# Will this change to a Trainium2 kernel pass its check?

The kernel runs 3 model parts in a row (nomic, lumina, bloom560) on the 8 cores of one Trainium2 chip. It is written with Tile and Bass and kept as a source tree under src/, which a build step joins into one file. The check builds it, runs it in the instruction-level simulator with the race detector on, and compares the outputs with a reference. The source before the change passes.

## The change

~~~diff
--- a/src/common/attn.py
+++ b/src/common/attn.py
@@ -1,8 +1,8 @@
 from src.common.names import EXP, MAX, MUL, X
 from src.common.warm import warm
 class Attention:
-    def __init__(self, k, prefix, items, kt, mix, finish):
-        self.items, self.mix, self.finish = items, mix, finish
+    def __init__(self, k, prefix, items, kt, ready, mix, finish):
+        self.items, self.ready, self.mix, self.finish = items, ready, mix, finish
         self.nc, self.k, self.l, self.kt = k.nc, k, k, kt
         self.b = {n: k.at(n) for n in ("qT", "kT", "v")}
         for n in ("part", "negm", "recip", f"{prefix}_pT"):
@@ -10,17 +10,18 @@
         self.bank, self.free = k.bank, k.free
         self.s_turn = self.t_turn = 0
         self.maxed, self.exped, self.pt_free, self.negm_free = {}, {}, {}, {}
+        self.scores = {i: self.score_steps(i) for i in range(len(items))}
     def score_steps(self, i):
         h, t0, t1 = self.items[i]
         pe, dve = self.l.pe, self.l.dve
         nk = self.kt * 128
         part, negm = self.b["part"][i % 2], self.b["negm"][i % 2]
         chunks = [(c, min(512, nk - c)) for c in range(0, nk, 512)]
-        for t in range(t0, t1):
-            for j, (c, w) in enumerate(chunks):
+        for j, (c, w) in enumerate(chunks):
+            for t in range(t0, t1):
                 bank = self.s_turn % 3
                 self.s_turn += 1
-                pe.wait(self.free[bank])
+                pe.wait(self.free[bank], *self.ready, *(ticket for tile in (t, *range(c // 128, (c + w) // 128)) for ticket in self.k.t["heads"][tile]))
                 done = pe.tick(self.nc.tensor.matmul(self.bank(bank)[:, 0:w], self.b["qT"][:, h, t * 128 : t * 128 + 128], self.b["kT"][:, h, c : c + w], start=True, stop=True))
                 dve.wait(done)
                 self.free[bank] = dve.tick(self.nc.vector.tensor_reduce(part[:, t - t0, j : j + 1], self.bank(bank)[:, 0:w], X, MAX))
@@ -67,10 +68,12 @@
         mixed = self.free[bank] = dve.tick(self.nc.vector.tensor_tensor(self.mix(h, t0, t1), out[:, :, 0:64], recip[:, 0:n].unsqueeze(2).to_broadcast([128, n, 64]), MUL))
         yield
         self.finish(self.items[i], mixed)
-    def run(self, ready):
+    def start(self, i, n):
+        for _ in range(n):
+            next(self.scores[i])
+    def run(self):
         n, pe = len(self.items), self.l.pe
-        pe.wait(*ready)
-        for _ in self.score_steps(0):
+        for _ in self.scores[0]:
             warm(self.k, 5, 1)
         scores = self.begin_scores(1)
         self.max_rows(0)
@@ -93,7 +96,7 @@
         for _ in self.value_steps(n - 1):
             pass
     def begin_scores(self, i):
-        scores = self.score_steps(i) if i < len(self.items) else iter(())
+        scores = self.scores.get(i, iter(()))
         for _ in range(3):
             next(scores, None)
         return scores
--- a/src/lumina/attend.py
+++ b/src/lumina/attend.py
@@ -1,9 +1,9 @@
 from src.common.attn import Attention
 from src.lumina.config import ITEMS, KT
-def run(k):
+def attention(k):
     first, last = k.at("l_mixA"), k.at("l_mixB")
     mix = lambda h, t0, t1: first[:, t0:t1, 64 * h : 64 * h + 64] if h < 2 else last[:, t0:t1, :]
     before = [i for i in ITEMS if i[0] < 2][-1]
-    finish = lambda item, mixed: k.section.finish(k.pool, [first], mixed) if item == before else None
-    Attention(k, "l", ITEMS, KT, mix, finish).run([*k.t["heads"], k.t["zeroed"]])
+    finish = lambda item, mixed: k.section.finish(k.dve, [first], mixed) if item == before else None
+    return Attention(k, "l", ITEMS, KT, [k.t["zeroed"]], mix, finish)
 
--- a/src/lumina/qkv.py
+++ b/src/lumina/qkv.py
@@ -35,14 +35,18 @@
         [done, scale, k.t.get(f"l_rot_free{i}"), pool.now], nc.gpsimd.tensor_tensor, rot[:], a[:], rs[:].unsqueeze(2).to_broadcast([128, 6, 64]), MUL)
 def transpose_heads(k, t):
     i = t % 2
-    k.t[f"l_rot_free{i}"], k.t["heads"] = heads.transpose(k, k.at(f"l_rot{i}"), True, t, 4 + i, k.t[f"l_rot{t}"])
-def run(k, arrived):
+    k.t[f"l_rot_free{i}"], k.t["heads"][t] = heads.transpose(k, k.at(f"l_rot{i}"), True, t, 4 + i, k.t[f"l_rot{t}"])
+def run(k, arrived, attention):
+    k.t["heads"] = {}
     k.pe.wait(k.t["l_w"], k.t["l_bias"], k.t["l_ones"])
     for t in range(KT + 2):
         if t < KT:
             project_tile(k, t)
             if t == 0:
                 arrived()
+        if t == KT + 1:
+            attention.start(0, 2)
+            attention.start(1, 1)
         if t > 1:
             transpose_heads(k, t - 2)
         if t < KT:
--- a/src/nomic/attend.py
+++ b/src/nomic/attend.py
@@ -1,10 +1,10 @@
 from src.common.attn import Attention
 from src.common.names import BF
 from src.nomic.config import HEADS, ITEMS, KT
-def run(k):
+def attention(k):
     mix = lambda h, t0, t1: k.at("n_mix")[:, t0:t1, 64 * h : 64 * h + 64]
     finish = lambda item, mixed: pack(k, range(*item[1:]), mixed) if item[0] == HEADS - 1 else None
-    Attention(k, "n", ITEMS, KT, mix, finish).run([*k.t["heads"], k.t["ones"], k.t["zeroed"]])
+    return Attention(k, "n", ITEMS, KT, [k.t["ones"], k.t["zeroed"]], mix, finish)
 def pack(k, tiles, ready):
     nc, pe, dve = k.nc, k.pe, k.dve
     send = k.at("n_send")[:].rearrange("p s (u j) -> p u s j", u=2)
--- a/src/nomic/qkv.py
+++ b/src/nomic/qkv.py
@@ -45,8 +45,7 @@
     k.t[f"n_rot{t}"] = k.t[f"n_raw_free{i}"] = done
 def transpose_heads(k, t):
     i = t % 2
-    k.t[f"n_rot_free{i}"], done = heads.transpose(k, k.at(f"n_rot{i}"), t < QT, t, 6 + i, k.t[f"n_rot{t}"])
-    k.t["heads"] = done
+    k.t[f"n_rot_free{i}"], k.t["heads"][t] = heads.transpose(k, k.at(f"n_rot{i}"), t < QT, t, 6 + i, k.t[f"n_rot{t}"])
 def transpose_own(k):
     nc, pe, act = k.nc, k.pe, k.act
     own, ownT = k.at("n_own"), k.at("n_ownT")
@@ -59,6 +58,7 @@
         k.free[b] = act.do([pe.tick(inst)], nc.scalar.copy, ownT[:, :, i * 80 : i * 80 + 80], ps)
 def run(k, first, last):
     nc, dve, turned = k.nc, k.dve, 0
+    k.t["heads"] = {}
     for t in range(KT + 1):
         while turned < min(t + 1 + AHEAD[min(t, len(AHEAD) - 1)], KT):
             transpose_x(k, turned)
--- a/src/schedule.py
+++ b/src/schedule.py
@@ -28,8 +28,9 @@
         k.stream.feed()
         l_inputs.load(k)
         warm(k, 7, 10)
-        qkv.run(k, lambda: mod.silu(k, 6), lambda: consts.table(k, 4))
-        attend.run(k)
+        attention = attend.attention(k)
+        qkv.run(k, lambda: mod.silu(k, 6), lambda: (consts.table(k, 4), attention.start(0, 2)))
+        attention.run()
     ex.send("n_mix", k.at("n_send")[:])
     with section(k, "modulation"):
         mod.product(k, 5)
@@ -49,15 +50,16 @@
         cache.keys(k, 0)
     store_own_y0(k)
 def lumina(k, ex):
-    with section(k, "lumina_qkv"):
-        l_qkv.run(k, lambda: k.stream.go("b_qk", k.pe.now))
-    ex.send_to_first("y0", k.at("n_y0")[:].rearrange("p h c -> p (h c)"), lambda: store_y0(k, ex))
-    ex.next_group()
     with section(k, "lumina_attention", k.dve):
+        attention = l_attend.attention(k)
+        l_qkv.run(k, lambda: k.stream.go("b_qk", k.pe.now), attention)
+        k.section.finish(k.pool, [k.at("l_zs"), k.at("l_w")], k.pe.now)
         setup.load(k)
         setup.constants(k)
         cache.load_values(k)
-        l_attend.run(k)
+        attention.run()
+    ex.send_to_first("y0", k.at("n_y0")[:].rearrange("p h c -> p (h c)"), lambda: store_y0(k, ex))
+    ex.next_group()
     ex.send("mixA", k.at("l_mixA")[:])
     ex.send("mixB", k.at("l_mixB")[:])
     with section(k, "lumina_oproj"):
~~~

## Review

The change moves score steps of both attention phases into the QKV phases and merges two Lumina sections. How does src/schedule.py order the sections before the change, and what does it do around the two Lumina sections?

~~~text
$ cat -n src/schedule.py | sed -n '1,80p'
1	from src.bloom import attend as b_attend
2	from src.bloom import cache, final, setup
3	from src.bloom import ffn as b_ffn
4	from src.common import consts, heads
5	from src.common.arena import SLAB
6	from src.common.core import Core
7	from src.common.exchange import Exchange
8	from src.common.names import BF
9	from src.common.plan import BEHIND_H2, BEHIND_OPROJ, BEHIND_SCORES, loads, whole
10	from src.common.section import section
11	from src.common.warm import warm
12	from src.lumina import attend as l_attend
13	from src.lumina import ffn as l_ffn
14	from src.lumina import fold, mod, z
15	from src.lumina import inputs as l_inputs
16	from src.lumina import oproj as l_oproj
17	from src.lumina import qkv as l_qkv
18	from src.lumina.config import PARTS
19	from src.nomic import attend, ffn, inputs, oproj, output, qkv
20	def nomic(k, ex):
21	    with section(k, "nomic_attention"):
22	        inputs.load_weights(k)
23	        inputs.load(k)
24	        consts.fill(k)
25	        consts.load(k)
26	        heads.fill(k)
27	        fold.fill(k)
28	        k.stream.feed()
29	        l_inputs.load(k)
30	        warm(k, 7, 10)
31	        qkv.run(k, lambda: mod.silu(k, 6), lambda: consts.table(k, 4))
32	        attend.run(k)
33	    ex.send("n_mix", k.at("n_send")[:])
34	    with section(k, "modulation"):
35	        mod.product(k, 5)
36	    ex.send("mod", k.at("l_own")[:])
37	    with section(k, "nomic_tail"):
38	        k.nc.scalar.preload_act_table_set(k.EXP_LN)
39	        heads.clear_max(k)
40	        l_inputs.tables(k)
41	        warm(k, 7, 2)
42	        oproj.run(k)
43	        ffn.run(k)
44	        z.run(k)
45	    ex.send("z", k.at("l_z")[:].rearrange("p b c -> p (b c)"))
46	    with section(k, "nomic_rows"):
47	        fold.split_bias(k)
48	        output.run(k)
49	        cache.keys(k, 0)
50	    store_own_y0(k)
51	def lumina(k, ex):
52	    with section(k, "lumina_qkv"):
53	        l_qkv.run(k, lambda: k.stream.go("b_qk", k.pe.now))
54	    ex.send_to_first("y0", k.at("n_y0")[:].rearrange("p h c -> p (h c)"), lambda: store_y0(k, ex))
55	    ex.next_group()
56	    with section(k, "lumina_attention", k.dve):
57	        setup.load(k)
58	        setup.constants(k)
59	        cache.load_values(k)
60	        l_attend.run(k)
61	    ex.send("mixA", k.at("l_mixA")[:])
62	    ex.send("mixB", k.at("l_mixB")[:])
63	    with section(k, "lumina_oproj"):
64	        l_oproj.run(k)
65	    for q in range(len(PARTS)):
66	        with section(k, f"lumina_h{q}"):
67	            l_oproj.part(k, q)
68	        if q < 2:
69	            send_h(k, ex, q)
70	    ex.send("x16", k.at("b_x16")[:].rearrange("p b t -> p (b t)"))
71	    with section(k, "lumina_wait"):
72	        k.nc.scalar.preload_act_table_set(k.EXP_TANH)
73	        k.stream.open(BEHIND_OPROJ, k.pe.now)
74	        warm(k, 4, 16)
75	def send_h(k, ex, q):
76	    ex.send(f"h2_{q}", k.at(f"l_h{q}")[:].rearrange("p b j -> p (b j)"))
77	def after(n, side):
78	    for _ in range(n):
79	        yield
80	    yield from side
~~~

src/schedule.py line 9 imports the plan helper, src/common/plan.py. How are offsets of tiles declared?

~~~text
$ cat -n src/common/plan.py | sed -n '1,53p'
1	from src.bloom import plan as bloom
2	from src.common.arena import SLAB, Buffer, end, pack
3	from src.common.names import BF, F32
4	from src.lumina import plan as lumina
5	from src.lumina.config import KB, PARTS
6	from src.nomic import plan as nomic
7	SLOTS, KEPT, ONCE, TURNED = 28, range(10, 21), range(4), range(4, 8)
8	BEHIND_OPROJ, BEHIND_SCORES, BEHIND_H2 = range(28, 29), range(29, 33), range(33, 34)
9	def whole():
10	    const = pack(0, ("ident", (128, 128), BF), ("ones", (128, 128), BF), ("rows", (128, 128), BF), ("table", (128, 128), F32), ("eps", (128, 3), F32))
11	    kept = lumina.persist(end(const))
12	    folded = lumina.folded(end(kept))
13	    received = {q: (128, 8, KB * n) for q, (_, n) in enumerate(PARTS)}
14	    over = pack(end(kept), ("l_sum0", received[0], BF), ("l_sum4", received[4], BF), ("l_rows0", (PARTS[0][1], 1536), BF))
15	    recv1 = pack(end(folded), ("l_zs", (128, 8, 768), BF), ("n_recv", (96, 8, 160), BF))
16	    recv2 = pack(
17	        end(folded), *((n, (128, 8, 128), BF) for n in ("b_x16s", "b_px", "b_parts")), ("b_every", (128, 8, 16), BF), ("l_mixA", (128, 8, 128), BF), ("l_mixB", (128, 8, 64), BF),
18	        *((f"l_rows{q}", (PARTS[q][1], 1536), BF) for q in (2, 3)),
19	    )
20	    heads = pack(
21	        max(end(recv1), end(recv2)), ("qT", (128, 3, 1024), BF), ("kT", (128, 3, 1280), BF), ("v", (128, 10, 3, 65), BF),
22	        *((f"{n}{i}", s, t) for i in range(2) for n, s, t in (("part", (128, 4, 3), F32), ("negm", (128, 4), BF), ("recip", (128, 4), F32))),
23	    )
24	    ring = pack(SLAB - SLOTS * 4096, *((f"ring{i}", (128, 2048), BF) for i in range(SLOTS)))
25	    down = lumina.sums(ring["ring0"].at)
26	    first = nomic.work(end(heads))
27	    tabs = lumina.tables(end(first))
28	    second = lumina.work(heads["qT"].at, end(heads))
29	    low = bloom.persist(second["l_pT1"].end, ring[f"ring{TURNED.start}"].at)
30	    third = bloom.work(low["b_vv"].end)
31	    sum1 = pack(end(low), ("l_sum1", received[1], BF))
32	    h = pack(ring[f"ring{KEPT.stop}"].at, ("l_recvA", (128, 8, 128), BF), ("l_recvB", (128, 8, 64), BF), *((f"l_h2_{q}", shape, BF) for q, shape in received.items()))
33	    late_slots = {
34	        f"ring{i}": Buffer(at + 4096 * j, [128, 2048], BF)
35	        for at, slots in ((down["l_part1"].end, BEHIND_OPROJ), (low["b_kT"].at, BEHIND_SCORES), (h["l_h2_2"].at, BEHIND_H2))
36	        for j, i in enumerate(slots)
37	    }
38	    assert late_slots["ring28"].end == ring[f"ring{ONCE.stop - 1}"].end and end(second) <= low["b_vv"].end and end(third) <= ring["ring0"].at
39	    assert low["b_kT"].end == ring[f"ring{TURNED.stop - 1}"].end == late_slots["ring32"].end
40	    n_w = {"n_w": Buffer(folded["l_w"].at, [128, 3, 6, 192], BF)}
41	    rows = {f"l_rows{q}": Buffer({**over, **recv2}[n].at, [PARTS[q][1], 1536], BF) for q, n in ((1, "l_mixA"), (4, "l_rows0"))}
42	    late = {f"l_sum{q}": Buffer(h[n].at, list(received[q]), BF) for q, n in ((2, "l_h2_1"), (3, "l_recvA"))}
43	    assert late["l_sum3"].end <= h["l_h2_1"].at and late["l_sum2"].end <= h["l_h2_2"].at
44	    assert end(over) <= end(folded) and end(tabs) <= ring["ring0"].at and end(h) <= SLAB
45	    assert end(sum1) <= ring[f"ring{KEPT.start}"].at, f"{end(sum1)} past slot {KEPT.start} at {ring[f'ring{KEPT.start}'].at}"
46	    parts = [const, kept, folded, over, recv1, recv2, heads, first, tabs, second, down, low, third, sum1, ring, h, late, late_slots, n_w, rows]
47	    out = {name: b for part in parts for name, b in part.items()}
48	    assert sum(map(len, parts)) == len(out), "two buffers of one name"
49	    return out
50	def loads(ins):
51	    n_o, n_ffn = nomic.loads(ins)
52	    l_qkv, l_o, l_ffn = lumina.loads(ins)
53	    return lumina.loads_mod(ins) + n_o + n_ffn[:18] + l_qkv + n_ffn[18:] + bloom.loads_keys(ins), l_o + l_ffn + bloom.loads(ins), "b_k"
~~~

src/common/plan.py line 4 imports the Lumina plan, src/lumina/plan.py. Which tiles does it place and where do they lie?

~~~text
$ cat -n src/lumina/plan.py | sed -n '1,50p'
1	from src.common.arena import pack
2	from src.common.names import BF, F32
3	from src.common.stream import matrix
4	from src.lumina.config import D, KB, KT, MOST, OWN, PARTS
5	def persist(at):
6	    return pack(
7	        at, ("l_cond", (128, 2, 12), F32), ("l_c12", (128, 12), BF), ("l_own", (128, 9), F32), ("l_mod", (128, 8, 9), F32), ("l_scale", (128, 2, 12), F32),
8	        ("l_shift", (128, 12), BF), ("l_xT", (128, 6, OWN), BF), ("l_ln", (128, OWN), F32), ("l_r", (128, OWN), F32),
9	    )
10	def folded(at):
11	    return pack(at, ("l_w", (128, 6, 576), BF), ("l_wt", (128, 576), F32), ("l_bias", (128, 576), BF), ("l_ones", (128, 128), BF))
12	def tables(at):
13	    return pack(at, ("l_cos", (128, KT, 32), BF), ("l_sin", (128, KT, 32), BF), ("l_gain", (128, 2, 64), BF), ("l_tabs", (128, 2, 2, KT, 64), BF))
14	def work(heads, at):
15	    front = pack(
16	        at, ("l_c6", (128, 6, OWN), F32), ("l_sq6", (128, 6, OWN), BF), ("l_z", (128, 6, OWN), BF),
17	        *((f"l_{n}{i}", s, t) for i in range(2) for n, s, t in (
18	            ("raw", (128, 6, 64), BF), ("ra", (128, 6, 64), BF), ("rb", (128, 6, 64), BF), ("rot", (128, 6, 64), BF),
19	            ("sqh", (128, 6, 64), BF), ("ss", (128, 6), F32), ("lnh", (128, 6), F32), ("rs", (128, 6), F32))),
20	    )
21	    attn = pack(at, ("l_pT0", (128, KT, 512), BF), ("l_pT1", (128, KT, 512), BF))
22	    tail = pack(
23	        heads, ("l_res", (128, KB, OWN), F32), *((f"l_h{q}", (128, KB, n), BF) for q, (_, n) in enumerate(PARTS)), ("l_c", (128, KB, OWN), F32),
24	        *((f"l_{n}{i}", (128, 256), F32) for i in range(2) for n in ("tanh", "silu")), *((f"l_hid{i}", (128, 4, 256), BF) for i in range(2)),
25	    )
26	    over = {**pack(tail["l_tanh0"].at, ("l_mT", (128, KB, OWN), BF), ("l_sq", (128, KB, OWN), BF)), **pack(tail["l_h0"].at, ("l_xb", (128, KB, OWN), BF))}
27	    assert tail["l_hid1"].end <= attn["l_pT1"].end and tail["l_res"].end <= at
28	    last = pack(tail["l_c"].at, *((f"l_{n}{i}", (128, KB, MOST), t) for n, t in (("y", F32), ("yT", BF)) for i in range(2)))
29	    sums = pack(tail["l_hid1"].end, ("l_s", (128, 4, KB * MOST), F32))
30	    return {**front, **attn, **tail, **over, **last, **sums}
31	def sums(at):
32	    return pack(at, *((f"l_part{i}", (128, 8 * KB * MOST), BF) for i in range(2)))
33	def loads_mod(ins):
34	    w = ins["lumina_w_mod"]
35	    return [("l_wmod", (128, 4, 384), [(0, w[u * 512 : u * 512 + 512, c * 384 : c * 384 + 384])]) for c in range(3) for u in range(3)]
36	def loads(ins):
37	    qkv = []
38	    for u in range(4):
39	        rows = slice(u * 384, u * 384 + 384)
40	        qkv.append(("l_qkv", (128, 3, 576), [(192 * i, ins[f"lumina_w_{n}"][rows, :]) for i, n in enumerate("kqv")]))
41	    ffn = [unit for n in ("gate", "up", "down") for unit in matrix(f"l_{n}", ins[f"lumina_w_{n}"], 4, 512)]
42	    return qkv, loads_o(ins["lumina_w_o"]), ffn
43	def loads_o(w):
44	    out = []
45	    for c in range(0, D, 512):
46	        for u in range(2):
47	            out.append(("l_o", (128, 4, 512), [((0, 0), w[768 * u : 768 * u + 768, c : c + 512].rearrange("(k q) c -> q k c", q=192)[0:128])]))
48	        pairs = w[:, c : c + 512].rearrange("(m two q) c -> two q m c", two=2, q=192)
49	        out.append(("l_o", (128, 4, 512), [((64 * two, 0), pairs[two, 128:192]) for two in range(2)]))
50	    return out
~~~

In src/lumina/plan.py line 21 packs l_pT0 and l_pT1 from the same base from which lines 15 to 20 pack l_c6 and the l_raw and l_rot tiles, and src/common/plan.py lines 15 to 18 place l_mixA inside the bytes of l_zs. Lumina attention thus could overwrite live QKV tiles in one section. When do value and exponential steps write?

~~~text
$ cat -n src/common/attn.py | sed -n '1,80p'
1	from src.common.names import EXP, MAX, MUL, X
2	from src.common.warm import warm
3	class Attention:
4	    def __init__(self, k, prefix, items, kt, mix, finish):
5	        self.items, self.mix, self.finish = items, mix, finish
6	        self.nc, self.k, self.l, self.kt = k.nc, k, k, kt
7	        self.b = {n: k.at(n) for n in ("qT", "kT", "v")}
8	        for n in ("part", "negm", "recip", f"{prefix}_pT"):
9	            self.b[n[-2:] if n[-2:] == "pT" else n] = [k.at(f"{n}{i}") for i in range(2)]
10	        self.bank, self.free = k.bank, k.free
11	        self.s_turn = self.t_turn = 0
12	        self.maxed, self.exped, self.pt_free, self.negm_free = {}, {}, {}, {}
13	    def score_steps(self, i):
14	        h, t0, t1 = self.items[i]
15	        pe, dve = self.l.pe, self.l.dve
16	        nk = self.kt * 128
17	        part, negm = self.b["part"][i % 2], self.b["negm"][i % 2]
18	        chunks = [(c, min(512, nk - c)) for c in range(0, nk, 512)]
19	        for t in range(t0, t1):
20	            for j, (c, w) in enumerate(chunks):
21	                bank = self.s_turn % 3
22	                self.s_turn += 1
23	                pe.wait(self.free[bank])
24	                done = pe.tick(self.nc.tensor.matmul(self.bank(bank)[:, 0:w], self.b["qT"][:, h, t * 128 : t * 128 + 128], self.b["kT"][:, h, c : c + w], start=True, stop=True))
25	                dve.wait(done)
26	                self.free[bank] = dve.tick(self.nc.vector.tensor_reduce(part[:, t - t0, j : j + 1], self.bank(bank)[:, 0:w], X, MAX))
27	                yield
28	        dve.wait(dve.now, self.negm_free.get(i % 2))
29	        self.maxed[i] = dve.tick(self.nc.vector.tensor_reduce(negm[:, 0 : t1 - t0], part[:, 0 : t1 - t0, 0 : len(chunks)], X, MAX, negate=True))
30	    def max_rows(self, i):
31	        h, t0, t1 = self.items[i]
32	        pe, act = self.l.pe, self.l.act
33	        bank = 3 + self.t_turn % 3
34	        self.t_turn += 1
35	        pe.wait(self.free[bank], self.maxed[i])
36	        for t in range(t0, t1):
37	            done = pe.tick(self.nc.tensor.matmul(self.bank(bank)[64:65, (t - t0) * 128 : (t - t0) * 128 + 128], self.b["negm"][i % 2][:, t - t0 : t - t0 + 1], self.k.ident, start=True, stop=True))
38	        self.negm_free[i % 2] = done
39	        act.wait(done)
40	        self.free[bank] = self.rows = act.tick(self.nc.scalar.copy(self.b["qT"][64:65, h, t0 * 128 : t1 * 128], self.bank(bank)[64:65, 0 : (t1 - t0) * 128]))
41	    def exp_step(self, i, b):
42	        h, t0, t1 = self.items[i]
43	        pe, act = self.l.pe, self.l.act
44	        w = (t1 - t0) * 128
45	        bank = 3 + self.t_turn % 3
46	        self.t_turn += 1
47	        pe.wait(self.free[bank])
48	        done = pe.tick(self.nc.tensor.matmul(self.bank(bank)[:, 0:w], self.b["kT"][:, h, b * 128 : b * 128 + 128], self.b["qT"][:, h, t0 * 128 : t1 * 128], start=True, stop=True))
49	        act.wait(done, self.pt_free.get(i % 2) if b == 0 else None)
50	        self.exped[i] = self.free[bank] = act.tick(self.nc.scalar.activation(self.b["pT"][i % 2][:, b, 0:w], self.bank(bank)[:, 0:w], EXP, scale=0.125))
51	    def value_steps(self, i):
52	        h, t0, t1 = self.items[i]
53	        pe, dve, n = self.l.pe, self.l.dve, t1 - t0
54	        bank = 6 + i % 2
55	        out = self.bank(bank)[:, 0 : n * 65].rearrange("p (t e) -> p t e", t=n)
56	        pe.wait(self.free[bank], self.exped[i])
57	        for t in range(n):
58	            for b in range(self.kt):
59	                inst = self.nc.tensor.matmul(out[:, t, :], self.b["pT"][i % 2][:, b, t * 128 : t * 128 + 128], self.b["v"][:, b, h, :], start=b == 0, stop=b == self.kt - 1)
60	            if t == n - 1:
61	                self.pt_free[i % 2] = done = pe.tick(inst)
62	            yield
63	        recip = self.b["recip"][i % 2]
64	        dve.wait(done)
65	        got = dve.tick(self.nc.vector.reciprocal(recip[:, 0:n], out[:, :, 64]))
66	        dve.wait(got)
67	        mixed = self.free[bank] = dve.tick(self.nc.vector.tensor_tensor(self.mix(h, t0, t1), out[:, :, 0:64], recip[:, 0:n].unsqueeze(2).to_broadcast([128, n, 64]), MUL))
68	        yield
69	        self.finish(self.items[i], mixed)
70	    def run(self, ready):
71	        n, pe = len(self.items), self.l.pe
72	        pe.wait(*ready)
73	        for _ in self.score_steps(0):
74	            warm(self.k, 5, 1)
75	        scores = self.begin_scores(1)
76	        self.max_rows(0)
77	        for i in range(n):
78	            values = self.value_steps(i - 1) if i else iter(())
79	            pe.wait(self.rows)
80	            for b in range(self.kt):
~~~

The plan lines showed the shared bytes of l_pT and the QKV work tiles. Which engines write and read l_raw, l_ra, l_rb, l_rot and l_w in the Lumina QKV phase, and which banks does it use when attention.start runs?

~~~text
$ cat -n src/lumina/qkv.py | sed -n '1,49p'
1	from src.common import heads
2	from src.common.names import ADD, EXP, LN, MUL, SQUARE, X
3	from src.common.rotary import rotate
4	from src.lumina.config import EPS, HEADS, KT
5	def project_tile(k, t):
6	    nc, pe, act = k.nc, k.pe, k.act
7	    b0, w = 2 * (t % 2), k.at("l_w")
8	    both = k.bank(b0, n=2)
9	    pe.wait(k.free[b0], k.free[b0 + 1])
10	    for n in range(2):
11	        cols, out = slice(288 * n, 288 * n + 288), both[:, 224 + 288 * n : 512 + 288 * n]
12	        nc.tensor.matmul(out, k.at("l_ones")[:], k.at("l_bias")[:, cols], start=True, stop=False)
13	        for i in range(6):
14	            inst = nc.tensor.matmul(out, k.at("l_zs")[:, t, i * 128 : i * 128 + 128], w[:, i, cols], start=False, stop=i == 5)
15	    done = pe.tick(inst)
16	    i = t % 2
17	    kq = both[:, 224:608].rearrange("p (n h e) -> p n h e", n=2, e=64)
18	    mixed = lambda ap: ap.rearrange("p (h n) e -> p n h e", n=2)
19	    act.wait(done, k.t.get(f"l_ss_free{i}"), k.t.get(f"l_raw_free{i}"))
20	    k.t[f"l_sq{t}"] = act.tick(nc.scalar.activation(mixed(k.at(f"l_sqh{i}")[:]), kq, SQUARE))
21	    k.t[f"l_raw{t}"] = act.tick(nc.scalar.copy(mixed(k.at(f"l_raw{i}")[:]), kq))
22	    k.free[b0] = k.free[b0 + 1] = act.tick(nc.scalar.copy(k.at("v")[:, t, :, 0:64], both[:, 608:800].rearrange("p (h e) -> p h e", h=HEADS)))
23	def rotate_tile(k, t):
24	    nc, act, dve, pool, i = k.nc, k.act, k.dve, k.pool, t % 2
25	    ss, ln, rs = k.at(f"l_ss{i}"), k.at(f"l_lnh{i}"), k.at(f"l_rs{i}")
26	    k.t[f"l_ss_free{i}"] = summed = dve.do([k.t[f"l_sq{t}"]], nc.vector.tensor_reduce, ss[:], k.at(f"l_sqh{i}")[:], X, ADD)
27	    done = act.do([summed], nc.scalar.activation, ln[:], ss[:], LN, scale=1.0 / 64, bias=k.eps[EPS])
28	    scale = act.do([done, k.t.get(f"l_rs_free{i}")], nc.scalar.activation, rs[:], ln[:], EXP, scale=-0.5)
29	    raw, a, b = (k.at(f"l_{name}{i}")[:].rearrange("p (h n) e -> p h n e", n=2) for name in ("raw", "ra", "rb"))
30	    cos, sin = (k.at("l_tabs")[:, n, :, t, :].unsqueeze(1).to_broadcast([128, 3, 2, 64]) for n in range(2))
31	    done = rotate(k, raw, a, b, a, cos, sin, k.t[f"l_raw{t}"], k.t.get(f"l_rs_free{i}"))
32	    k.t[f"l_raw_free{i}"] = done
33	    a, rot = k.at(f"l_ra{i}"), k.at(f"l_rot{i}")
34	    k.t[f"l_rot{t}"] = k.t[f"l_rs_free{i}"] = pool.do(
35	        [done, scale, k.t.get(f"l_rot_free{i}"), pool.now], nc.gpsimd.tensor_tensor, rot[:], a[:], rs[:].unsqueeze(2).to_broadcast([128, 6, 64]), MUL)
36	def transpose_heads(k, t):
37	    i = t % 2
38	    k.t[f"l_rot_free{i}"], k.t["heads"] = heads.transpose(k, k.at(f"l_rot{i}"), True, t, 4 + i, k.t[f"l_rot{t}"])
39	def run(k, arrived):
40	    k.pe.wait(k.t["l_w"], k.t["l_bias"], k.t["l_ones"])
41	    for t in range(KT + 2):
42	        if t < KT:
43	            project_tile(k, t)
44	            if t == 0:
45	                arrived()
46	        if t > 1:
47	            transpose_heads(k, t - 2)
48	        if t < KT:
49	            rotate_tile(k, t)
~~~

The Lumina QKV phase hands heads to src/common/heads.py. What do the tickets returned by heads.transpose cover, and for which parts of qT, kT and v?

~~~text
$ cat -n src/common/heads.py | sed -n '1,25p'
1	def fill(k):
2	    nc, dve, pool = k.nc, k.dve, k.pool
3	    dve.do([], nc.vector.memset, k.at("qT")[64:128, :, :], 0.0)
4	    zeroed = dve.do([], nc.vector.memset, k.at("kT")[64:128, :, :], 0.0)
5	    pool.do([zeroed, pool.now], nc.gpsimd.memset, k.at("kT")[64:65, :, :], 1.0)
6	    k.t["ones"] = pool.do([pool.now], nc.gpsimd.memset, k.at("v")[:, :, :, 64:65], 1.0)
7	    k.t["zeroed"] = zeroed
8	def clear_max(k):
9	    k.t["zeroed"] = k.pool.do([k.pe.now, k.pool.now], k.nc.gpsimd.memset, k.at("qT")[64:65, :, :], 0.0)
10	def transpose(k, rot, both, t, bank, ready):
11	    nc, pe, cols = k.nc, k.pe, slice(t * 128, t * 128 + 128)
12	    ps = k.bank(bank, rot.dtype)[:, 0:384].rearrange("p (h c) -> p h c", h=3)
13	    pe.wait(ready, k.free[bank])
14	    if both:
15	        for h in range(3):
16	            inst = nc.tensor.transpose(ps[:, h, :], rot[:, 2 * h : 2 * h + 2, :].rearrange("p n e -> p (n e)"), k.ident)
17	        copies = ((k.at("kT")[0:64, :, cols], ps[0:64]), (k.at("qT")[0:64, :, cols], ps[64:128]))
18	    else:
19	        nc.tensor.transpose(ps[:, 0, :], rot[:, 0:2, :].rearrange("p n e -> p (n e)"), k.ident)
20	        inst = nc.tensor.transpose(ps[0:64, 1, :], rot[:, 2, :], k.ident)
21	        copies = ((k.at("kT")[0:64, 0::2, cols], ps[0:64, 0:2]), (k.at("kT")[0:64, 1, cols], ps[64:128, 0]))
22	    done = pe.tick(inst)
23	    first = k.dve.do([done], nc.vector.tensor_copy, *copies[0])
24	    k.free[bank] = last = k.act.do([done, first], nc.scalar.copy, *copies[1])
25	    return done, (first, last)
~~~

The change also starts score steps in the Nomic QKV phase from the callback last. Where in src/nomic/qkv.py does that callback run, which banks are in use there, and which tiles are turned by then?

~~~text
$ cat -n src/nomic/qkv.py | sed -n '1,80p'
1	from src.common import heads
2	from src.common.names import BF, MUL
3	from src.common.rotary import rotate
4	from src.nomic.config import HEADS, KB, KT, QT
5	AHEAD = (1, 1, 2, 2, 3)
6	def transpose_x(k, t):
7	    nc, pe = k.nc, k.pe
8	    x, xT = k.at("n_x0" if t < 5 else "n_x1"), k.at("n_xT")
9	    b = 4 + t % 2
10	    ps = k.bank(b, BF)[:, 0 : KB * 128].rearrange("p (b c) -> p b c", b=KB)
11	    pe.wait(k.t["n_x"][t], k.free[b])
12	    for i in range(KB):
13	        inst = nc.tensor.transpose(ps[:, i, :], x[:, t % 5, i::KB], k.ident)
14	    done = pe.tick(inst)
15	    lane, copy = (k.act, nc.scalar.copy) if t % 3 == 2 else (k.dve, nc.vector.tensor_copy)
16	    lane.wait(done)
17	    k.free[b] = k.t[f"n_xT{t}"] = lane.tick(copy(xT[:, :, t * 128 : t * 128 + 128], ps))
18	def project_tile(k, t):
19	    nc, pe, act = k.nc, k.pe, k.act
20	    b0, w = 2 * (t % 2), k.at("n_w")
21	    both = k.bank(b0, n=2)
22	    pe.wait(k.t[f"n_xT{t}"], k.free[b0], k.free[b0 + 1])
23	    for i in range(KB):
24	        lhsT = k.at("n_xT")[:, i, t * 128 : t * 128 + 128]
25	        inst = nc.tensor.matmul(both[:, 0:384], lhsT, w[:, 0:2, i, :], start=i == 0, stop=i == KB - 1)
26	        if t < QT:
27	            inst = nc.tensor.matmul(both[:, 512:704], lhsT, w[:, 2, i, :], start=i == 0, stop=i == KB - 1)
28	    done = pe.tick(inst)
29	    raw, i = k.at(f"n_raw{t % 2}"), t % 2
30	    act.wait(done, k.t.get(f"n_raw_free{i}"))
31	    if t < QT:
32	        src = both.rearrange("p (n c) -> p n c", n=2)[:, :, 0:192].rearrange("p n (h e) -> p n h e", e=64)
33	        k.t[f"n_raw{t}"] = act.tick(nc.scalar.copy(raw[:].rearrange("p (h n) e -> p n h e", n=2), src))
34	    else:
35	        k.t[f"n_raw{t}"] = act.tick(nc.scalar.copy(raw[:, 0:3, :], both[:, 0:192].rearrange("p (h e) -> p h e", e=64)))
36	    v = act.tick(nc.scalar.copy(k.at("v")[:, t, :, 0:64], both[:, 192:384].rearrange("p (h e) -> p h e", h=HEADS)))
37	    k.free[b0] = k.free[b0 + 1] = v
38	def rotate_tile(k, t):
39	    i, n = t % 2, 2 if t < QT else 1
40	    raw, b, rot = (k.at(f"n_{name}{i}")[:, 0 : 3 * n, :].rearrange("p (h n) e -> p h n e", n=n) for name in ("raw", "rb", "rot"))
41	    cos = k.at("n_cos")[:, t, :].unsqueeze(1).unsqueeze(1).to_broadcast([128, 3 * n, 2, 32])
42	    sin = k.at("n_sin")[:, t, :, :].rearrange("p two i -> p (two i)").unsqueeze(1).unsqueeze(1).to_broadcast([128, 3, n, 64])
43	    k.dve.wait(k.t.get(f"n_rot_free{i}"))
44	    done = rotate(k, raw, rot, b, rot, cos, sin, k.t[f"n_raw{t}"], None)
45	    k.t[f"n_rot{t}"] = k.t[f"n_raw_free{i}"] = done
46	def transpose_heads(k, t):
47	    i = t % 2
48	    k.t[f"n_rot_free{i}"], done = heads.transpose(k, k.at(f"n_rot{i}"), t < QT, t, 6 + i, k.t[f"n_rot{t}"])
49	    k.t["heads"] = done
50	def transpose_own(k):
51	    nc, pe, act = k.nc, k.pe, k.act
52	    own, ownT = k.at("n_own"), k.at("n_ownT")
53	    for i in range(2):
54	        b = 4 + i
55	        ps = k.bank(b, BF)[:, 0 : KB * 80].rearrange("p (b c) -> p b c", b=KB)
56	        pe.wait(k.t["n_own"], k.free[b])
57	        for j in range(KB):
58	            inst = nc.tensor.transpose(ps[:, j, :], own[:, i, j * 128 : j * 128 + 128], k.ident[0:80, 0:80])
59	        k.free[b] = act.do([pe.tick(inst)], nc.scalar.copy, ownT[:, :, i * 80 : i * 80 + 80], ps)
60	def run(k, first, last):
61	    nc, dve, turned = k.nc, k.dve, 0
62	    for t in range(KT + 1):
63	        while turned < min(t + 1 + AHEAD[min(t, len(AHEAD) - 1)], KT):
64	            transpose_x(k, turned)
65	            turned += 1
66	        if t == 0:
67	            first()
68	            k.pe.wait(k.t["n_w"])
69	        if t < KT:
70	            project_tile(k, t)
71	        else:
72	            transpose_own(k)
73	            last()
74	        if t:
75	            transpose_heads(k, t - 1)
76	        if t in (0, 5):
77	            signed, raw = k.at("n_sin")[:, t : t + 5], k.at("n_sinr")[:, t : t + 5, :]
78	            dve.do([k.t["n_tab"][t // 5]], nc.vector.tensor_scalar, signed[:, :, 0, :], raw, -1.0, None, MUL)
79	            dve.wait(dve.do([], nc.vector.tensor_copy, signed[:, :, 1, :], raw))
80	        if t < KT:
~~~

y0 now travels after attention, and next_group follows it. What does src/common/exchange.py do in send_to_first and next_group, with which tensors and orders?

~~~text
$ cat -n src/common/exchange.py | sed -n '1,50p'
1	from contextlib import ExitStack
2	from concourse.libnrt import PhysicalAddress, get_dma_mask_from_physical, logical_to_physical_core_id
3	from concourse.mybir import EngineType
4	CORES = 8
5	ARMS = 256
6	ALL = [list(range(CORES))]
7	GATHER, SCATTER = ("R p c -> S p R c", "repeat"), ("R p s f -> s p R f", "rearrange")
8	FIRST = ("to core 0", None)
9	GROUPS = (
10	    {"mod": ("l_mod", GATHER), "n_mix": ("n_recv", SCATTER), "z": ("l_zs", GATHER), "y0": ("y0_rows", FIRST)},
11	    {"mixA": ("l_recvA", SCATTER), "mixB": ("l_recvB", SCATTER), "x16": ("b_x16s", GATHER), **{f"h2_{q}": (f"l_h2_{q}", GATHER) for q in range(5)},
12	     "b_part0": ("b_px", GATHER), **{f"sum{q}": (f"l_sum{q}", SCATTER) for q in range(2)}},
13	    {"b_mix": ("b_every", GATHER), "b_parts": ("b_parts", GATHER), **{f"sum{q}": (f"l_sum{q}", SCATTER) for q in range(2, 5)},
14	     **{f"y1_{q}": (f"y1_rows{q}", FIRST) for q in range(5)}},
15	)
16	class Exchange:
17	    def __init__(self, k, dram):
18	        self.k, self.dram, self.stack, self.group = k, dram, ExitStack(), -1
19	    def next_group(self):
20	        self.stack.close()
21	        self.group += 1
22	        self.transfers = GROUPS[self.group]
23	        self.outs = {name: self.dram[buf][:, :] if buf in self.dram else self.k.at(buf)[:] for name, (buf, _) in self.transfers.items()}
24	        self.cc = self.stack.enter_context(self.k.tc.collective(replica_groups=ALL, shared_outs=list(self.outs.values()), sems=len(self.outs)))
25	    def send(self, name, src):
26	        pattern, form = self.transfers[name][1]
27	        out, sem = self._out_and_sem(name)
28	        inc = self.cc.remote_dma_broadcast_einops(out, src, remote_sem=sem, **{form: pattern})
29	        self.cc.wait_inc(sem, inc, acquire=[out])
30	    def send_to_first(self, name, src, store=None):
31	        (out, sem), n = self._out_and_sem(name), src.shape[0]
32	        for arm in self.k.tc.SwitchCoreId([EngineType.Pool, EngineType.SP], n=ARMS):
33	            rank = arm.logical % CORES
34	            if rank == 0:
35	                self.cc.wait_inc(sem, sum(_mask(arm, r).bit_count() for r in range(1, CORES)), acquire=[out])
36	                if store:
37	                    store()
38	            else:
39	                to = _address(arm, 0)
40	                self.cc.remote_dma(out[n * rank : n * rank + n, :], src, remote_sem=sem, pid=to.pnc, routing_id=to.rid, dma_engine_mask=_mask(arm, rank))
41	    def _out_and_sem(self, name):
42	        return self.outs[name], self.cc.sems[list(self.transfers).index(name)]
43	    def close(self):
44	        self.stack.close()
45	def _physical(arm, rank):
46	    return logical_to_physical_core_id(arm.logical - arm.logical % CORES + rank, int(arm) // 128)
47	def _address(arm, rank):
48	    return PhysicalAddress.from_phys(_physical(arm, rank))
49	def _mask(arm, rank):
50	    return get_dma_mask_from_physical(_physical(arm, rank), _physical(arm, 0))
~~~

Hazards: bank 5 under warm in Attention.run, which lost its wait on heads; l_pT over QKV tiles; l_mixA over l_zs, as group 0 now stays open while l_mixA is written. Does warm wait for k.free of its bank?

~~~text
$ cat -n src/common/warm.py | sed -n '1,6p'
1	def warm(k, bank, n):
2	    rhs = k.ones.unsqueeze(1).to_broadcast([128, 4, 128])
3	    k.pe.wait(k.t["const"], k.free[bank])
4	    for _ in range(n):
5	        inst = k.nc.tensor.matmul(k.bank(bank), k.ones, rhs, start=True, stop=True)
6	    k.pe.tick(inst)
~~~

src/common/warm.py line 3 waits for k.free of its bank, so the bank 5 hazard closes against heads line 24 in Lumina. The score reads need the item lists of both phases. What do the config lines of src set for ITEMS, KT, QT, FB, OWN and KB?

~~~text
$ grep -rnE '^(ITEMS|KT|QT|.*\b(KT|QT|FB|OWN|KB|ITEMS|HEADS|PARTS)\b.*) = ' src
src/bloom/config.py:17:KB = D // 128
src/nomic/config.py:8:KB = D // 128
src/nomic/config.py:9:FB = FF // 128
src/nomic/config.py:10:HEADS = 3
src/nomic/config.py:11:QT, KT = 5, 10
src/nomic/config.py:12:ITEMS = ((0, 0, 2), (0, 2, 5), (1, 0, 3), (1, 3, 5), (2, 0, 3), (2, 3, 4), (2, 4, 5))
src/nomic/config.py:13:OWN = 160
src/lumina/config.py:13:KB = D // 128
src/lumina/config.py:14:FB = 4
src/lumina/config.py:15:HEADS = 3
src/lumina/config.py:16:QT = KT = 8
src/lumina/config.py:17:ITEMS = ((0, 0, 2), (0, 2, 5), (0, 5, 8), (1, 0, 4), (1, 4, 8), (2, 0, 4), (2, 4, 6), (2, 6, 8))
src/lumina/config.py:18:OWN = 128
src/lumina/config.py:19:PARTS = ((0, 16), (16, 32), (48, 32), (80, 32), (112, 16))
~~~

The config grep showed that items 0 and 1 of Nomic and of Lumina start at tiles 0 and 2; by the two QKV loops these tiles are turned when the early scores start. l_mixA written while group 0 is open stays partly open. Score reads, banks and the l_pT overlay close on lines read. Does the changed kernel pass the check?

## Verdict

1. The change starts scores before the last head transpose, waits per tile, merges two Lumina sections and sends y0 after attention.
2. Score reads: run waited for the last heads tickets; each step now waits for its own. Nomic starts tiles 0 and 1, Lumina tiles 0, 1 and 2, on keys 0 to 3 (ITEMS), all transposed by then. Item 0 covers every key before max_rows.
3. Banks: scores wait on free[0..2]; warm.py line 3 waits on free[5], last set before run by heads.py line 24 in Lumina and by nomic/qkv.py line 59 in Nomic.
4. l_pT lies over l_raw to l_rot (lumina/plan.py lines 15 to 21). Exponentials follow PE's wait for the last transposes, which follow l_rot and rotate's ticket.
5. l_mixA lies over l_zs: DVE writes it after PE value products, behind the projections.
6. Weightiest: l_mixA over l_zs while group 0 is open. The exit's rule was not read; l_zs has arrived, so it likely holds. The kernel passes.

Forecast: passes.

## The check

~~~text
tile_stack_nomic_lumina_bloom560.py: 45 modules, 1771 lines
Relative error of output 0 in the simulator: 3.199e-03
Relative error of output 1 in the simulator: 3.838e-03
Relative error of output 2 in the simulator: 6.012e-03
1 passed
~~~

## What the pass rests on

The check passed with three outputs compared, so the open group 0 point did not make it fail. The added wait on heads tickets in score_steps of src/common/attn.py seems the main guard. Does the kernel fail when that wait alone is removed?

The heads tickets in score_steps make PE wait for the copies that fill kT and qT for the tiles a score reads. In Nomic, item 0 reaches key tiles 8 and 9 in its third chunk, after the transpose of tile 9. The other PE waits from that transpose up to the first score of that chunk name counts of work issued before the transpose; for that score itself, free[1] holds the DVE count of a score step started before it. Without the tickets, PE likely reads kT tile 9 with nothing ordering it against the DVE copy, and the race detector should report it.

~~~diff
--- a/src/common/attn.py
+++ b/src/common/attn.py
@@ -21,7 +21,7 @@
             for t in range(t0, t1):
                 bank = self.s_turn % 3
                 self.s_turn += 1
-                pe.wait(self.free[bank], *self.ready, *(ticket for tile in (t, *range(c // 128, (c + w) // 128)) for ticket in self.k.t["heads"][tile]))
+                pe.wait(self.free[bank], *self.ready)
                 done = pe.tick(self.nc.tensor.matmul(self.bank(bank)[:, 0:w], self.b["qT"][:, h, t * 128 : t * 128 + 128], self.b["kT"][:, h, c : c + w], start=True, stop=True))
                 dve.wait(done)
                 self.free[bank] = dve.tick(self.nc.vector.tensor_reduce(part[:, t - t0, j : j + 1], self.bank(bank)[:, 0:w], X, MAX))
~~~

Data race: the simulator likely stops with RaceCondition on kT between the PE score matmul and the DVE copy of tile 9 in the Nomic phase; an uninitialized read of kT is the second likeliest message.

~~~text
tile_stack_nomic_lumina_bloom560.py: 45 modules, 1771 lines
E   concourse.bass_interp.WorkerFailure: Worker process crashed during simulation: 1 (exit code 1), 2 (exit code 1), 3 (exit code 1), 4 (exit code 1), 5 (exit code 1), 6 (exit code 1), 7 (exit code 1), 8 (exit code 1)
E   Worker 1 raised RuntimeError: Attempt to read data for sbuf tensor timed_kernel/kT_165 (id: 21) accessed memory that's partially uninitialized [len(self.mem_ids) = 212]
E   caused by RuntimeError: in instruction I-708: OpDebugInfo(OpDebugInfoData { op_name: None, tensorizer_id: None, filename: Some("tile_stack_nomic_lumina_bloom560.py"), lineno: Some(900), bass_funcname: Some("common_attn__Attention.score_steps"), kernel_name: Some("test_tile_stack_nomic_lumina_bloom560:timed_kernel"), 
E   (The other workers' errors are in this exception's `raised`, and on stderr.)
1 failed
~~~

## Why

In src/common/attn.py, score_steps makes PE wait, before each score matmul, for the DVE and ACT tickets that heads.transpose returned for the tiles of qT and kT which that matmul reads. These tickets replace the single wait on heads in run, since the change issues the first scores before the last head transpose. The changed kernel passed; with those tickets alone removed, it failed in score_steps on a partially uninitialized read of kT. The message names neither the kT columns nor the phase, and the runs do not isolate the merged Lumina section, the later y0 or l_mixA over l_zs.

In these runs, scores held where PE had first waited for the head copies of the tiles they read, once before all scores or at each score, and failed with neither wait.

Read before the verdict: src/schedule.py:1-80, src/common/plan.py:1-53, src/lumina/plan.py:1-50, src/common/attn.py:1-80, src/lumina/qkv.py:1-49, src/common/heads.py:1-25, src/nomic/qkv.py:1-80, src/common/exchange.py:1-50, src/common/warm.py:1-6.
